# Will this change to a Trainium2 kernel pass its check?

The kernel runs 3 model parts in a row (whispe, codegen350, persimmon) on the 8 cores of one Trainium2 chip. It is written with Tile and Bass and kept as a source tree under src/, which a build step joins into one file. The check builds it, runs it in the instruction-level simulator with the race detector on, and compares the outputs with a reference. The source before the change passes.

## The change

~~~diff
--- a/src/codegen350/tables.py
+++ b/src/codegen350/tables.py
@@ -3,7 +3,7 @@
 def pe_turn(k):
     k.pe.wait_ge(k.s["ln_ea"], 1)
     k.pe.wait_ge(k.s["ln_eb"], 1)
-    k.pe.wait_ge(k.s["c_load"], 16 * 15)
+    k.pe.wait_ge(k.s["c_angle"], 32)
     out = k.bank[2][:].bitcast(BF)
     for i, name in enumerate(("cos", "sin")):
         for m in range(4):
--- a/src/common/consts.py
+++ b/src/common/consts.py
@@ -2,26 +2,35 @@
 from src.common.types import ALU, AX
 NEG = -(2.0 ** 100)
 EARLY = 4
-SEMS = ("c_pool", "c_early", "c_load", "c_vec", "c_vec2", "c_sel")
+LOADED = 16 * (len(VECTORS) - EARLY + 4)
+BANK = 6
+SEMS = ("c_pool", "c_early", "c_load", "c_angle", "c_cols", "c_vec", "c_vec2", "c_sel")
 IDENT, FILLED, SHAPED = 2, 12, 19
+def _row(k, queue, dst, name, sem):
+    queue.dma_start(dst, k.ins[name].rearrange("(o n) -> o n", o=1)).then_inc(k.s[sem], 16)
 def _vector(k, queue, name, parts, cols, first, sem):
-    src = k.ins[name].rearrange("(h p k) -> p h k", h=parts, p=128)
-    dst = k.t["vb"][:, first:first + parts * cols].rearrange("p (h k) -> p h k", h=parts)
-    queue.dma_start(dst, src).then_inc(k.s[sem], 16)
-def _row(k, queue, dst, name, sem):
-    queue.dma_start(k.t[dst][:], k.ins[name].rearrange("(o n) -> o n", o=1)).then_inc(k.s[sem], 16)
+    _row(k, queue, k.t["vrow"][:, 128 * first:128 * (first + parts * cols)], name, sem)
 def act_early(k):
     for v in VECTORS[:EARLY]:
         _vector(k, k.act, *v, "c_early")
-    _row(k, k.act, "bv", "whispe_b_v", "c_early")
+    _row(k, k.act, k.t["bv"][:], "whispe_b_v", "c_early")
 def sp_late(k):
     for v in VECTORS[EARLY:]:
         _vector(k, k.sp, *v, "c_load")
     for dst, name in (("bo", "whispe_b_o"), ("bd1", "whispe_b_down"), ("bd2", "codegen350_b_down"), ("bd3", "persimmon_b_down")):
-        _row(k, k.sp, dst, name, "c_load")
+        _row(k, k.sp, k.t[dst][:], name, "c_load")
+def sp_angles(k):
     for name in ("cos", "sin"):
-        k.sp.dma_start(k.t[name][:], k.ins["codegen350_" + name].rearrange("(p m) d -> p m d", p=128)).then_inc(k.s["c_load"], 16)
-LOADED = 16 * (len(VECTORS) - EARLY + 6)
+        k.sp.dma_start(k.t[name][:], k.ins["codegen350_" + name].rearrange("(p m) d -> p m d", p=128)).then_inc(k.s["c_angle"], 16)
+def pe_columns(k, late):
+    k.pe.wait_ge(k.s["c_load" if late else "c_early"], LOADED if late else 16 * (EARLY + 1))
+    for name, parts, cols, first in VECTORS[EARLY:] if late else VECTORS[:EARLY]:
+        for h in range(parts):
+            row = k.t["vrow"][:, 128 * (first + h * cols):128 * (first + h * cols + cols)]
+            for j in range(cols):
+                at = first + h * cols + j
+                mm = k.pe.matmul(k.bank[BANK][:, at:at + 1], row[:, j::cols], k.t["ones"][0:1, 0:1], start=True, stop=True)
+    mm.then_inc(k.s["c_cols"], 1)
 def pool_ident(k):
     s = k.s["c_pool"]
     k.pool.memset(k.t["ident"][:], 1.0).then_inc(s, 1)
@@ -45,11 +54,12 @@
     k.pool.affine_select(t["spread"][:, :, 0], t["spread"][:, :, 0], [[0, 2], [-1, 16], [0, 2]], ALU.is_equal, 0.0, base=0, channel_multiplier=1).then_inc(s, 1)
     k.pool.affine_select(t["spread"][:, :, 1], t["spread"][:, :, 1], [[0, 2], [0, 16], [0, 2]], ALU.is_equal, 0.0, base=-16, channel_multiplier=1).then_inc(s, 1)
 def dve_early(k):
-    k.dve.wait_ge(k.s["c_early"], 16 * (EARLY + 1))
-    k.dve.tensor_copy(k.t["vf"][:, 0:18], k.t["vb"][:, 0:18]).then_inc(k.s["c_vec"], 1)
-def pool_late(k):
-    k.pool.wait_ge(k.s["c_load"], LOADED)
-    k.pool.tensor_copy(k.t["vf"][:, 18:98], k.t["vb"][:, 18:98]).then_inc(k.s["c_vec2"], 1)
+    k.dve.wait_ge(k.s["c_cols"], 1)
+    k.dve.tensor_copy(k.t["vf"][:, 0:18], k.bank[BANK][:, 0:18]).then_inc(k.s["c_vec"], 1)
+    k.dve.tensor_copy(k.t["vb"][:], k.bank[BANK][:, 8:16]).then_inc(k.s["c_vec"], 1)
+def dve_late(k):
+    k.dve.wait_ge(k.s["c_cols"], 2)
+    k.dve.tensor_copy(k.t["vf"][:, 18:98], k.bank[BANK][:, 18:98]).then_inc(k.s["c_vec2"], 1)
 def dve_sel(k):
     k.dve.wait_ge(k.s["c_pool"], FILLED + 1)
     with k.nc.allow_low_precision("sums of one 1 and zeros"):
--- a/src/common/plan.py
+++ b/src/common/plan.py
@@ -1,4 +1,4 @@
-from src.common.arena import CONST, END, RING, Place
+from src.common.arena import CONST, END, RING, B, Place
 from src.common.types import BF, F32, KB
 _C = CONST
 PLACES = {
@@ -11,7 +11,8 @@
     "maskT": Place(_C + 1440, (128, 128), BF),
     "swap": Place(_C + 1696, (128, 64, 2), BF),
     "spread": Place(_C + 1952, (128, 2, 2, 16, 2), BF),
-    "vb": Place(_C + 2208, (128, 104), BF),
+    "vb": Place(_C + 2208, (128, 8), BF),
+    "vrow": Place(B + 19 * KB, (1, 98 * 128), BF, "start", "norm1"),
     "vf": Place(_C + 2432, (128, 104), F32),
     "bv": Place(_C + 2880, (1, 128), BF),
     "hello": Place(_C + 3456, (128, 8, 16), BF),
--- a/src/common/stream.py
+++ b/src/common/stream.py
@@ -16,11 +16,11 @@
                 at += out[name].bytes
         assert at <= WEIGHTS + SLOT * (n % SLOTS + 1), n
     return out
-def issue(k, loads, n, queue=None):
-    load, queue = loads[n], queue or k.sp
+def issue(k, loads, n):
+    load = loads[n]
     for name, value in load.credit:
-        queue.wait_ge(k.s[name], value)
+        k.sp.wait_ge(k.s[name], value)
     for name, to, source, pattern, sizes, cut, _ in load.parts:
         view = k.ins[source].rearrange(pattern, **sizes)
-        queue.dma_start(k.t[name][to], view[cut]).then_inc(k.s[f"w{n % SLOTS}"], 16)
+        k.sp.dma_start(k.t[name][to], view[cut]).then_inc(k.s[f"w{n % SLOTS}"], 16)
 
--- a/src/schedule/first.py
+++ b/src/schedule/first.py
@@ -15,12 +15,16 @@
 from src.whispe import outproj as o1
 from src.whispe import qkv as q1
 def sp(k, loads):
-    for m in range(6):
+    for m in (0, 1, 2, 3):
         n1.sp_tokens(k, m)
+    stream.issue(k, loads, 0)
+    for m in (4, 5):
+        n1.sp_tokens(k, m)
+    consts.sp_late(k)
     for n in (1, 2, 3, 4):
         stream.issue(k, loads, n)
+    consts.sp_angles(k)
     o1.sp_own_rows(k)
-    consts.sp_late(k)
     for n in range(5, 15):
         stream.issue(k, loads, n)
 def pool(k):
@@ -30,7 +34,6 @@
     for m in range(6):
         n1.pool_rstd(k, m)
     consts.pool_shape(k)
-    consts.pool_late(k)
     for g in (0, 1):
         o1.pool_deal(k, g)
     for g in (0, 1):
@@ -54,16 +57,17 @@
 def dve(k):
     q1.dve_pads(k)
     n1.dve_moments(k, 0)
+    consts.dve_early(k)
     n1.dve_moments(k, 1)
     n1.dve_scale(k, 0)
     n1.dve_moments(k, 2)
     n1.dve_moments(k, 3)
     n1.lift(k, 1)
-    consts.dve_early(k)
     fold.dve(k)
+    n1.lift(k, 3)
     n1.dve_moments(k, 4)
-    n1.lift(k, 3)
     n1.dve_moments(k, 5)
+    consts.dve_late(k)
     consts.dve_sel(k)
     n1.dve_scale(k, 5)
     q1.dve_values(k, 0)
@@ -101,15 +105,14 @@
     a2.dve(k)
     for q in (6, 7):
         mlp.dve_part(k, q, m2.PIECES[q][1][1])
-def act(k, loads):
-    stream.issue(k, loads, 0, k.act)
+def act(k):
     consts.act_early(k)
     n1.act_scale(k, 1)
     n1.lift(k, 0)
     n1.act_scale(k, 2)
+    n1.act_scale(k, 3)
     n1.lift(k, 2)
     fold.act(k)
-    n1.act_scale(k, 3)
     n1.act_scale(k, 4)
     q1.act_evacuate(k, 0)
     n1.lift(k, 4)
@@ -146,19 +149,19 @@
         mlp.act_part(k, q, m2.PIECES[q][1][0])
 def pe(k):
     k.pe.wait_ge(k.s["c_pool"], 12)
-    warm.pe(k, 8, 2)
-    n1.pe_turn(k, 0)
-    warm.pe(k, 3, 2)
-    n1.pe_turn(k, 1)
-    warm.pe(k, 3, 2)
+    consts.pe_columns(k, late=False)
+    for m in (0, 1, 2):
+        n1.pe_turn(k, m)
+    consts.pe_columns(k, late=True)
+    warm.pe(k, 4, 2)
+    n1.pe_turn(k, 3)
     fold.pe(k)
-    n1.pe_turn(k, 2)
-    warm.pe(k, 3, 2)
-    n1.pe_turn(k, 3)
+    warm.pe(k, 2, 2)
     q1.pe(k, 0)
     n1.pe_turn(k, 4)
     q1.pe_values(k, 0)
     n1.pe_turn(k, 5)
+    k.pe.wait_ge(k.s["c_vec2"], 1)
     q1.pe(k, 1)
     q1.pe_values(k, 1)
     warm.pe(k, 6, 0)
@@ -235,7 +238,7 @@
 def emit(k, loads):
     sp(k, loads)
     pool(k)
-    act(k, loads)
+    act(k)
     dve(k)
     pe(k)
     end(k, "end1")
--- a/src/whispe/fold.py
+++ b/src/whispe/fold.py
@@ -8,16 +8,15 @@
     for c in range(8):
         k.dve.tensor_scalar_mul(k.t["wf1"][:, :, c], k.t["wqkv1"][:, :, c], k.t["vf"][:, g + c:g + c + 1]).then_inc(k.s["q1_wf"], 1)
 def pe(k):
-    w, b, bank = k.t["wqkv1"], COL["whispe_b_a"], k.bank[7]
+    w, bank = k.t["wqkv1"], k.bank[7]
     k.pe.wait_ge(k.s["w0"], 48)
-    k.pe.wait_ge(k.s["c_early"], 16 * 5)
+    k.pe.wait_ge(k.s["c_vec"], 2)
     for i in (0, 1):
         for c in range(8):
-            k.pe.matmul(bank[:, i:i + 1], w[:, i, c], k.t["vb"][:, b + c:b + c + 1], start=c == 0, stop=c == 7)
-    k.pe.wait_ge(k.s["c_pool"], 12)
+            k.pe.matmul(bank[:, i:i + 1], w[:, i, c], k.t["vb"][:, c:c + 1], start=c == 0, stop=c == 7)
     k.pe.matmul(bank[0:1, 128:256], k.t["ones"][0:1, 0:1], k.t["bv"][:], start=True, stop=False)
     for c in range(8):
-        mm = k.pe.matmul(bank[0:1, 128:256], k.t["vb"][:, b + c:b + c + 1], w[:, 2, c], start=False, stop=c == 7)
+        mm = k.pe.matmul(bank[0:1, 128:256], k.t["vb"][:, c:c + 1], w[:, 2, c], start=False, stop=c == 7)
     mm.then_inc(k.s["q1_fs"], 1)
 def act(k):
     vf, bank = k.t["vf"], k.bank[7]
--- a/src/whispe/outproj.py
+++ b/src/whispe/outproj.py
@@ -17,7 +17,6 @@
     r = slice(*ROWS[g])
     if g == 0:
         k.pe.wait_ge(k.s["xo"], 48)
-        k.pe.wait_ge(k.s["c_load"], 16 * 15)
         k.pe.wait_ge(k.s["a1_mx"], 24)
     else:
         k.pe.wait_ge(k.s["a1_ex"], 18)
~~~

## Review

The diff routes the constant vectors through a new tile vrow and bank 6, and drops several waits. In src/common/consts.py, the file with the largest hunk, where does VECTORS come from, and which semaphores guarded vb and vf before the change?

~~~text
$ cat -n src/common/consts.py | sed -n '1,70p'
1	from src.common.plan import VECTORS
2	from src.common.types import ALU, AX
3	NEG = -(2.0 ** 100)
4	EARLY = 4
5	SEMS = ("c_pool", "c_early", "c_load", "c_vec", "c_vec2", "c_sel")
6	IDENT, FILLED, SHAPED = 2, 12, 19
7	def _vector(k, queue, name, parts, cols, first, sem):
8	    src = k.ins[name].rearrange("(h p k) -> p h k", h=parts, p=128)
9	    dst = k.t["vb"][:, first:first + parts * cols].rearrange("p (h k) -> p h k", h=parts)
10	    queue.dma_start(dst, src).then_inc(k.s[sem], 16)
11	def _row(k, queue, dst, name, sem):
12	    queue.dma_start(k.t[dst][:], k.ins[name].rearrange("(o n) -> o n", o=1)).then_inc(k.s[sem], 16)
13	def act_early(k):
14	    for v in VECTORS[:EARLY]:
15	        _vector(k, k.act, *v, "c_early")
16	    _row(k, k.act, "bv", "whispe_b_v", "c_early")
17	def sp_late(k):
18	    for v in VECTORS[EARLY:]:
19	        _vector(k, k.sp, *v, "c_load")
20	    for dst, name in (("bo", "whispe_b_o"), ("bd1", "whispe_b_down"), ("bd2", "codegen350_b_down"), ("bd3", "persimmon_b_down")):
21	        _row(k, k.sp, dst, name, "c_load")
22	    for name in ("cos", "sin"):
23	        k.sp.dma_start(k.t[name][:], k.ins["codegen350_" + name].rearrange("(p m) d -> p m d", p=128)).then_inc(k.s["c_load"], 16)
24	LOADED = 16 * (len(VECTORS) - EARLY + 6)
25	def pool_ident(k):
26	    s = k.s["c_pool"]
27	    k.pool.memset(k.t["ident"][:], 1.0).then_inc(s, 1)
28	    k.pool.wait_ge(s, 1)
29	    k.pool.affine_select(k.t["ident"][:], k.t["ident"][:], [[-1, 128]], ALU.is_equal, 0.0, base=0, channel_multiplier=1).then_inc(s, 1)
30	def pool_fill(k):
31	    t, s = k.t, k.s["c_pool"]
32	    for name, value in (("half", -0.5), ("ones", 1.0), ("sel", 0.0), ("seltmp", 1.0), ("mask", 0.0), ("maskT", 0.0), ("spread", 1.0)):
33	        k.pool.memset(t[name][:], value).then_inc(s, 1)
34	    k.pool.memset(t["swap"][:, :, 0], -1.0).then_inc(s, 1)
35	    k.pool.memset(t["swap"][:, :, 1], 1.0).then_inc(s, 1)
36	    k.pool.memset(t["cosT"][:], 1.0).then_inc(s, 1)
37	def pool_shape(k):
38	    t, s = k.t, k.s["c_pool"]
39	    k.pool.wait_ge(s, FILLED)
40	    k.pool.affine_select(t["seltmp"][:], t["seltmp"][:], [[1, 16], [16, 8]], ALU.is_equal, 0.0, base=0, channel_multiplier=-1).then_inc(s, 1)
41	    for name, sign in (("mask", 1), ("maskT", -1)):
42	        k.pool.affine_select(t[name][:], t[name][:], [[-sign, 128]], ALU.is_ge, NEG, base=0, channel_multiplier=sign).then_inc(s, 1)
43	    for e in (0, 1):
44	        k.pool.affine_select(t["swap"][:, :, e], t["swap"][:, :, e], [[-2, 64]], ALU.is_equal, 0.0, base=e - 1, channel_multiplier=1).then_inc(s, 1)
45	    k.pool.affine_select(t["spread"][:, :, 0], t["spread"][:, :, 0], [[0, 2], [-1, 16], [0, 2]], ALU.is_equal, 0.0, base=0, channel_multiplier=1).then_inc(s, 1)
46	    k.pool.affine_select(t["spread"][:, :, 1], t["spread"][:, :, 1], [[0, 2], [0, 16], [0, 2]], ALU.is_equal, 0.0, base=-16, channel_multiplier=1).then_inc(s, 1)
47	def dve_early(k):
48	    k.dve.wait_ge(k.s["c_early"], 16 * (EARLY + 1))
49	    k.dve.tensor_copy(k.t["vf"][:, 0:18], k.t["vb"][:, 0:18]).then_inc(k.s["c_vec"], 1)
50	def pool_late(k):
51	    k.pool.wait_ge(k.s["c_load"], LOADED)
52	    k.pool.tensor_copy(k.t["vf"][:, 18:98], k.t["vb"][:, 18:98]).then_inc(k.s["c_vec2"], 1)
53	def dve_sel(k):
54	    k.dve.wait_ge(k.s["c_pool"], FILLED + 1)
55	    with k.nc.allow_low_precision("sums of one 1 and zeros"):
56	        k.dve.tensor_reduce(k.t["sel"][:, 80:96], k.t["seltmp"][:], AX.X, ALU.add).then_inc(k.s["c_sel"], 1)
~~~

Those lines gave the old guards: dve_early waits for c_early, pool_late for c_load, and the columns went straight into vb; VECTORS comes from src/common/plan.py. The hunk in src/schedule/first.py reorders n1.pe_turn, n1.lift and n1.act_scale. Which tiles, banks and counts do these steps in src/whispe/norm_in.py use, and does one of them touch bank 6?

~~~text
$ cat -n src/whispe/norm_in.py | sed -n '1,70p'
1	from src.common.types import ACT, ALU, BF, EPS
2	from src.whispe.config import LIFT_DVE, ON_DVE
3	SEMS = tuple(f"x{m}" for m in range(6)) + ("n1_st", "n1_ag", "n1_ve", "n1_pw", "n1_nb", "n1_sd", "n1_sa", "n1_tp", "n1_la", "n1_ld")
4	ACT_TILES = tuple(m for m in range(6) if m not in ON_DVE)
5	LIFT_ACT = tuple(m for m in range(6) if m not in LIFT_DVE)
6	def sp_tokens(k, m):
7	    x = k.ins["whispe_x"].rearrange("(m p) d -> m p d", p=128)
8	    k.sp.dma_start(k.t[f"x{m}"][:], x[m]).then_inc(k.s[f"x{m}"], 16)
9	def dve_moments(k, m):
10	    st, x = k.t["n1_st"], k.t[f"x{m}"]
11	    k.dve.wait_ge(k.s[f"x{m}"], 16)
12	    k.dve.bn_stats(st[:, m, 0:6], x[:, 0:512])
13	    k.dve.bn_stats(st[:, m, 6:12], x[:, 512:1024]).then_inc(k.s["n1_st"], 1)
14	    k.dve.wait_ge(k.s["n1_st"], m + 1)
15	    k.dve.bn_aggr(k.t["n1_mv"][:, m], st[:, m]).then_inc(k.s["n1_ag"], 1)
16	def pool_rstd(k, m):
17	    mv, ve, rs, nb = (k.t["n1_" + x] for x in ("mv", "ve", "rs", "nb"))
18	    k.pool.wait_ge(k.s["n1_ag"], m + 1)
19	    k.pool.tensor_scalar_add(ve[:, m:m + 1], mv[:, m, 1:2], EPS).then_inc(k.s["n1_ve"], 1)
20	    if m == 0:
21	        k.pool.wait_ge(k.s["c_pool"], 3)
22	    k.pool.wait_ge(k.s["n1_ve"], m + 1)
23	    k.pool.tensor_tensor(rs[:, m:m + 1], ve[:, m:m + 1], k.t["half"][:, 0:1], ALU.pow).then_inc(k.s["n1_pw"], 1)
24	    if m not in ON_DVE:
25	        k.pool.wait_ge(k.s["n1_pw"], m + 1)
26	        k.pool.tensor_scalar(nb[:, m:m + 1], mv[:, m, 0:1], rs[:, m:m + 1], -1.0, ALU.mult, ALU.mult).then_inc(k.s["n1_nb"], 1)
27	def dve_scale(k, m):
28	    k.dve.wait_ge(k.s["n1_pw"], m + 1)
29	    if m >= 3:
30	        k.dve.wait_ge(k.s["n1_tp"], m - 2)
31	    mean, rs = k.t["n1_mv"][:, m, 0:1], k.t["n1_rs"][:, m:m + 1]
32	    k.dve.tensor_scalar(k.t[f"n{m % 3}"][:], k.t[f"x{m}"][:], mean, rs, ALU.subtract, ALU.mult).then_inc(k.s["n1_sd"], 1)
33	def act_scale(k, m):
34	    k.act.wait_ge(k.s["n1_nb"], ACT_TILES.index(m) + 1)
35	    if m >= 3:
36	        k.act.wait_ge(k.s["n1_tp"], m - 2)
37	    nb, rs = k.t["n1_nb"][:, m:m + 1], k.t["n1_rs"][:, m:m + 1]
38	    k.act.activation(k.t[f"n{m % 3}"][:], k.t[f"x{m}"][:], ACT.Identity, bias=nb, scale=rs).then_inc(k.s["n1_sa"], 1)
39	def lifted(engine, k, m):
40	    if m in LIFT_DVE:
41	        engine.wait_ge(k.s["n1_ld"], LIFT_DVE.index(m) + 1)
42	    else:
43	        engine.wait_ge(k.s["n1_la"], LIFT_ACT.index(m) + 1)
44	def pe_turn(k, m):
45	    if m in ON_DVE:
46	        k.pe.wait_ge(k.s["n1_sd"], ON_DVE.index(m) + 1)
47	    else:
48	        k.pe.wait_ge(k.s["n1_sa"], ACT_TILES.index(m) + 1)
49	    if m >= 2:
50	        lifted(k.pe, k, m - 2)
51	    out, n = k.bank[m % 2][:].bitcast(BF), k.t[f"n{m % 3}"]
52	    for c in range(8):
53	        turn = k.pe.transpose(out[:, 128 * c:128 * c + 128], n[:, c::8], k.t["ident"][:])
54	    turn.then_inc(k.s["n1_tp"], 1)
55	def lift(k, m):
56	    src = k.bank[m % 2][:].bitcast(BF).rearrange("p (c t) -> p c t", c=8)
57	    out = k.t["hT"][:, :, 128 * m:128 * m + 128]
58	    if m in LIFT_DVE:
59	        k.dve.wait_ge(k.s["n1_tp"], m + 1)
60	        k.dve.tensor_copy(out, src).then_inc(k.s["n1_ld"], 1)
61	    else:
62	        k.act.wait_ge(k.s["n1_tp"], m + 1)
63	        k.act.copy(out, src).then_inc(k.s["n1_la"], 1)
~~~

The c_load and c_vec guards are known from src/common/consts.py, while the q1 steps that follow the new columns on the engines are not. From the hunk in src/schedule/first.py, which calls q1.pe and q1.pe_values around the new wait for c_vec2: which banks does src/whispe/qkv.py write and read, and which counts does it wait for?

~~~text
$ cat -n src/whispe/qkv.py | sed -n '1,70p'
1	from src.common.types import ACT
2	from src.whispe.config import GROUPS
3	SEMS = ("q1_mm", "q1_ev", "q1_vv", "q1_pad")
4	def dve_pads(k):
5	    for h in (0, 1):
6	        pad = slice(64 - 64 * h, 128 - 64 * h)
7	        k.dve.memset(k.t[f"q1{h}"][pad], 0.0).then_inc(k.s["q1_pad"], 1)
8	        k.dve.memset(k.t[f"k1{h}"][pad], 1.0).then_inc(k.s["q1_pad"], 1)
9	    k.dve.memset(k.t["v1"][:, :, :, 64:65], 1.0).then_inc(k.s["q1_pad"], 1)
10	def pe(k, g):
11	    a, b = GROUPS[g]
12	    k.pe.wait_ge(k.s["n1_la"], (2, 3)[g])
13	    k.pe.wait_ge(k.s["n1_ld"], (2, 3)[g])
14	    for i in (0, 1):
15	        for c in range(8):
16	            if g == 0 and i == 0:
17	                k.pe.wait_ge(k.s["q1_wf"], c + 1)
18	            out = k.bank[2 + 3 * g + i][:, 0:128 * (b - a)]
19	            mm = k.pe.matmul(out, k.t["wf1"][:, i, c], k.t["hT"][:, c, 128 * a:128 * b], start=c == 0, stop=c == 7)
20	        mm.then_inc(k.s["q1_mm"], 1)
21	def pe_values(k, g):
22	    a, b = GROUPS[g]
23	    if g == 0:
24	        k.pe.wait_ge(k.s["q1_fb"], 3)
25	    for m in range(a, b):
26	        out = k.bank[4 + 3 * g][:, 128 * (m - a):128 * (m - a) + 128]
27	        k.pe.matmul(out, k.t["ones"][0:1, :], k.t["vb1"][:], start=True, stop=False)
28	        for c in range(8):
29	            mm = k.pe.matmul(out, k.t["hT"][:, c, 128 * m:128 * m + 128], k.t["wf1"][:, 2, c], start=False, stop=c == 7)
30	    mm.then_inc(k.s["q1_mm"], 1)
31	def act_evacuate(k, g):
32	    a, b = GROUPS[g]
33	    for i, n in enumerate("qk"):
34	        k.act.wait_ge(k.s["q1_mm"], 3 * g + i + 1)
35	        bank = k.bank[2 + 3 * g + i]
36	        for h in (0, 1):
37	            r = slice(64 * h, 64 * h + 64)
38	            k.act.activation(k.t[f"{n}1{h}"][r, 128 * a:128 * b], bank[r, 0:128 * (b - a)], ACT.Identity, bias=k.t["qb1"][r, i:i + 1]).then_inc(k.s["q1_ev"], 1)
39	def dve_values(k, g):
40	    a, b = GROUPS[g]
41	    k.dve.wait_ge(k.s["q1_mm"], 3 * g + 3)
42	    src = k.bank[4 + 3 * g][:, 0:128 * (b - a)].rearrange("p (t h e) -> p t h e", t=b - a, h=2)
43	    k.dve.tensor_copy(k.t["v1"][:, a:b, :, 0:64], src).then_inc(k.s["q1_vv"], 1)
~~~

No: norm_in.py writes bank m % 2, and act_scale and dve_scale wait on n1_tp before reusing n0 to n2. qkv.py line 18 shows banks 5 and 6 for g 1, so q1.pe(1) writes bank 6, after the new c_vec2 wait. From the hunk in src/common/plan.py: which tiles hold the bytes from B + 19 KB, and is whispe_b_a at column 8?

~~~text
$ cat -n src/common/plan.py | sed -n '1,60p'
1	from src.common.arena import CONST, END, RING, Place
2	from src.common.types import BF, F32, KB
3	_C = CONST
4	PLACES = {
5	    "ident": Place(_C, (128, 128), BF),
6	    "ones": Place(_C + 256, (128, 128), BF),
7	    "sel": Place(_C + 512, (128, 176), BF),
8	    "seltmp": Place(_C + 896, (128, 16, 8), BF),
9	    "half": Place(_C + 1152, (128, 8), F32),
10	    "mask": Place(_C + 1184, (128, 128), BF),
11	    "maskT": Place(_C + 1440, (128, 128), BF),
12	    "swap": Place(_C + 1696, (128, 64, 2), BF),
13	    "spread": Place(_C + 1952, (128, 2, 2, 16, 2), BF),
14	    "vb": Place(_C + 2208, (128, 104), BF),
15	    "vf": Place(_C + 2432, (128, 104), F32),
16	    "bv": Place(_C + 2880, (1, 128), BF),
17	    "hello": Place(_C + 3456, (128, 8, 16), BF),
18	    "cos": Place(_C + 3136, (128, 4, 16), BF),
19	    "sin": Place(_C + 3264, (128, 4, 16), BF),
20	    "bo": Place(_C + 4 * KB, (1, 1024), BF),
21	    "bd1": Place(END - 4 * KB, (1, 1024), BF),
22	    "bd2": Place(END - 2 * KB, (1, 1024), BF),
23	    "bd3": Place(_C + 6 * KB, (1, 2048), BF),
24	    "cosT": Place(_C + 10 * KB, (32, 512), BF),
25	    "sinT": Place(_C + 11 * KB, (32, 512), BF),
26	    "ctab": Place(_C + 12 * KB, (128, 512), BF),
27	    "stab": Place(_C + 13 * KB, (128, 512), BF),
28	    "y0": Place(RING + 8 * KB, (96, 1024), BF),
29	} | {f"part{i}": Place(RING + 2 * KB * i, (128, 1024), BF) for i in range(4)}
30	VECTORS = (
31	    ("whispe_g_a", 1, 8, 0), ("whispe_b_a", 1, 8, 8), ("whispe_b_q", 1, 1, 16), ("whispe_b_k", 1, 1, 17),
32	    ("whispe_g_m", 1, 8, 18), ("whispe_b_m", 1, 8, 26), ("whispe_b_up", 1, 4, 34),
33	    ("codegen350_g_a", 1, 8, 38), ("codegen350_b_a", 1, 8, 46), ("codegen350_b_up", 1, 4, 54),
34	    ("persimmon_g_m", 2, 8, 58), ("persimmon_b_m", 2, 8, 74), ("persimmon_b_up", 1, 8, 90),
35	)
36	COL = {name: first for name, _, _, first in VECTORS}
~~~

The diff also drops or replaces waits on c_load and c_early, adds waits on c_vec and c_vec2, and shrinks vb. Which lines of src wait on these semaphores, read vb, cos, sin or a bias row, or place a tile relative to B?

~~~text
$ grep -rnE 'c_load|c_early|c_vec|"vb"|"cos"|"sin"|"bo"|"bd|Place\(B\b|^B |^B,|B, .*= |stream\.issue|consts\.(dve|pool|act|sp)' src
src/bringup/l2.py:19:    for name, rows in (("cos", 17), ("sin", 16)):
src/bringup/l1.py:49:    bo = row(k, "whispe_b_o", 1024, "bo")
src/bringup/l1.py:78:    wd, bd = weight(k, "whispe_w_down", 4, 1024, "wd"), row(k, "whispe_b_down", 1024, "bd")
src/common/arena.py:3:CONST, RING, WEIGHTS, A, B, END = 0, 14 * KB, 24 * KB, 104 * KB, 156 * KB, 204 * KB
src/common/mlp.py:19:    k.dve.wait_ge(k.s["c_vec2"], 1)
src/common/mlp.py:37:    k.act.wait_ge(k.s["c_vec2"], 1)
src/common/consts.py:5:SEMS = ("c_pool", "c_early", "c_load", "c_vec", "c_vec2", "c_sel")
src/common/consts.py:9:    dst = k.t["vb"][:, first:first + parts * cols].rearrange("p (h k) -> p h k", h=parts)
src/common/consts.py:15:        _vector(k, k.act, *v, "c_early")
src/common/consts.py:16:    _row(k, k.act, "bv", "whispe_b_v", "c_early")
src/common/consts.py:19:        _vector(k, k.sp, *v, "c_load")
src/common/consts.py:20:    for dst, name in (("bo", "whispe_b_o"), ("bd1", "whispe_b_down"), ("bd2", "codegen350_b_down"), ("bd3", "persimmon_b_down")):
src/common/consts.py:21:        _row(k, k.sp, dst, name, "c_load")
src/common/consts.py:22:    for name in ("cos", "sin"):
src/common/consts.py:23:        k.sp.dma_start(k.t[name][:], k.ins["codegen350_" + name].rearrange("(p m) d -> p m d", p=128)).then_inc(k.s["c_load"], 16)
src/common/consts.py:48:    k.dve.wait_ge(k.s["c_early"], 16 * (EARLY + 1))
src/common/consts.py:49:    k.dve.tensor_copy(k.t["vf"][:, 0:18], k.t["vb"][:, 0:18]).then_inc(k.s["c_vec"], 1)
src/common/consts.py:51:    k.pool.wait_ge(k.s["c_load"], LOADED)
src/common/consts.py:52:    k.pool.tensor_copy(k.t["vf"][:, 18:98], k.t["vb"][:, 18:98]).then_inc(k.s["c_vec2"], 1)
src/common/plan.py:14:    "vb": Place(_C + 2208, (128, 104), BF),
src/common/plan.py:18:    "cos": Place(_C + 3136, (128, 4, 16), BF),
src/common/plan.py:19:    "sin": Place(_C + 3264, (128, 4, 16), BF),
src/common/plan.py:20:    "bo": Place(_C + 4 * KB, (1, 1024), BF),
src/common/plan.py:21:    "bd1": Place(END - 4 * KB, (1, 1024), BF),
src/common/plan.py:22:    "bd2": Place(END - 2 * KB, (1, 1024), BF),
src/common/plan.py:23:    "bd3": Place(_C + 6 * KB, (1, 2048), BF),
src/whispe/fold.py:7:    k.dve.wait_ge(k.s["c_vec"], 1)
src/whispe/fold.py:13:    k.pe.wait_ge(k.s["c_early"], 16 * 5)
src/whispe/fold.py:16:            k.pe.matmul(bank[:, i:i + 1], w[:, i, c], k.t["vb"][:, b + c:b + c + 1], start=c == 0, stop=c == 7)
src/whispe/fold.py:20:        mm = k.pe.matmul(bank[0:1, 128:256], k.t["vb"][:, b + c:b + c + 1], w[:, 2, c], start=False, stop=c == 7)
src/whispe/fold.py:25:    k.act.wait_ge(k.s["c_vec"], 1)
src/whispe/outproj.py:20:        k.pe.wait_ge(k.s["c_load"], 16 * 15)
src/whispe/outproj.py:26:        k.pe.matmul(out, k.t["ones"][0:1, 0:OWN[g]], k.t["bo"][:, cols], start=True, stop=False)
src/whispe/finish.py:9:        k.pe.matmul(out, k.t["ones"][0:1, 0:OWN[g]], k.t["bd1"][:, cols], start=True, stop=False)
src/persimmon/plan.py:4:    "own3": Place(B, (128, 8, 32), BF, "hand3", "mlp3"),
src/persimmon/plan.py:5:    "nall3": Place(B + KB, (128, 8, 8, 32), BF, "hand3", "mlp3"),
src/persimmon/plan.py:6:    "hT3": Place(B + 5 * KB, (128, 16, 256), BF, "mlp3", "mlp3"),
src/persimmon/plan.py:7:    "rl0": Place(B + 13 * KB, (128, 256), F32, "mlp3", "mlp3"),
src/persimmon/plan.py:8:    "rl1": Place(B + 14 * KB, (128, 256), F32, "mlp3", "mlp3"),
src/persimmon/plan.py:9:    "hid3": Place(B + 15 * KB, (128, 8, 2, 128), BF, "mlp3", "mlp3"),
(60 lines in all)
~~~

The bank-6 writer in qkv.py is known, yet the fold that sits between pe_turn 3 and q1.pe is not. The hunk in src/whispe/fold.py indexes the shortened vb from 0, replaces the wait on c_early by one on c_vec and drops the one on c_pool. What does each engine's fold step wait for and touch, and does the wait on c_vec in the vector part stay sufficient?

~~~text
$ cat -n src/whispe/fold.py | sed -n '1,40p'
1	from src.common.plan import COL
2	from src.common.types import ACT, ALU
3	SEMS = ("q1_wf", "q1_fs", "q1_fb")
4	def dve(k):
5	    g = COL["whispe_g_a"]
6	    k.dve.wait_ge(k.s["w0"], 48)
7	    k.dve.wait_ge(k.s["c_vec"], 1)
8	    for c in range(8):
9	        k.dve.tensor_scalar_mul(k.t["wf1"][:, :, c], k.t["wqkv1"][:, :, c], k.t["vf"][:, g + c:g + c + 1]).then_inc(k.s["q1_wf"], 1)
10	def pe(k):
11	    w, b, bank = k.t["wqkv1"], COL["whispe_b_a"], k.bank[7]
12	    k.pe.wait_ge(k.s["w0"], 48)
13	    k.pe.wait_ge(k.s["c_early"], 16 * 5)
14	    for i in (0, 1):
15	        for c in range(8):
16	            k.pe.matmul(bank[:, i:i + 1], w[:, i, c], k.t["vb"][:, b + c:b + c + 1], start=c == 0, stop=c == 7)
17	    k.pe.wait_ge(k.s["c_pool"], 12)
18	    k.pe.matmul(bank[0:1, 128:256], k.t["ones"][0:1, 0:1], k.t["bv"][:], start=True, stop=False)
19	    for c in range(8):
20	        mm = k.pe.matmul(bank[0:1, 128:256], k.t["vb"][:, b + c:b + c + 1], w[:, 2, c], start=False, stop=c == 7)
21	    mm.then_inc(k.s["q1_fs"], 1)
22	def act(k):
23	    vf, bank = k.t["vf"], k.bank[7]
24	    k.act.wait_ge(k.s["q1_fs"], 1)
25	    k.act.wait_ge(k.s["c_vec"], 1)
26	    for i, n in enumerate("qk"):
27	        b = COL["whispe_b_" + n]
28	        k.act.activation(k.t["qb1"][:, i:i + 1], bank[:, i:i + 1], ACT.Identity, bias=vf[:, b:b + 1]).then_inc(k.s["q1_fb"], 1)
29	    k.act.copy(k.t["vb1"][:], bank[0:1, 128:256]).then_inc(k.s["q1_fb"], 1)
~~~

fold.py lines 7 and 25 wait for c_vec 1, covering the first copy into vf; whispe_b_a is at column 8 and 13 vectors are listed. arena.py puts B at 156 KB, so vrow spans 175 KB to 199.5 KB. Which tiles does src/whispe/plan.py place there during start to norm1?

~~~text
$ cat -n src/whispe/plan.py | sed -n '1,60p'
1	from src.common.arena import A, B, Place
2	from src.common.types import BF, F32, KB
3	_a, _b = A, B
4	PLACES = (
5	    {f"x{m}": Place(_a + 2 * KB * m, (128, 1024), BF, "start", "norm1") for m in range(6)}
6	    | {f"n{m}": Place(_a + 12 * KB + 2 * KB * m, (128, 1024), BF, "start", "norm1") for m in range(3)}
7	    | {"hT": Place(_a + 18 * KB, (128, 8, 768), BF, "norm1", "qkv1")}
8	    | {f"{n}1{h}": Place(_a + 30 * KB + 1536 * i, (128, 768), BF, "start", "attn1")
9	       for i, (n, h) in enumerate((n, h) for n in "qk" for h in (0, 1))}
10	    | {
11	        "v1": Place(_a + 36 * KB, (128, 6, 2, 66), BF, "start", "attn1"),
12	        "pT10": Place(_a + 38 * KB, (128, 2, 1536), BF, "attn1", "attn1"),
13	        "pT11": Place(_a + 44 * KB, (128, 2, 1536), BF, "attn1", "attn1"),
14	        "mix1": Place(_a + 50 * KB, (128, 2, 128), BF, "attn1", "attn1"),
15	        "n1_st": Place(_a + 51 * KB, (128, 6, 12), F32, "start", "norm1"),
16	        "n1_mv": Place(_a + 51 * KB + 288, (128, 6, 2), F32, "start", "norm1"),
17	        "n1_ve": Place(_a + 51 * KB + 352, (128, 8), F32, "start", "norm1"),
18	        "n1_rs": Place(_a + 51 * KB + 384, (128, 8), F32, "start", "norm1"),
19	        "n1_nb": Place(_a + 51 * KB + 576, (128, 8), F32, "start", "norm1"),
20	        "qb1": Place(_a + 51 * KB + 608, (128, 2), F32, "start", "qkv1"),
21	        "vb1": Place(_a + 51 * KB + 640, (1, 128), BF, "start", "qkv1"),
22	        "wf1": Place(_b + 13 * KB, (128, 3, 8, 128), BF, "start", "qkv1"),
23	        "a1_mx": Place(_a + 51 * KB + 416, (128, 6, 2, 2), F32, "attn1", "attn1"),
24	        "a1_nm": Place(_a + 51 * KB + 512, (128, 6, 2), BF, "attn1", "attn1"),
25	        "a1_rc": Place(_a + 51 * KB + 544, (128, 6, 2), F32, "attn1", "attn1"),
26	    }
27	    | {
28	        "mixT10": Place(_b, (128, 8, 64), BF, "attn1", "out1"),
29	        "mixT11": Place(_b + 1024, (128, 8, 32), BF, "attn1", "out1"),
30	        "mixR10": Place(_b + 1536, (128, 8, 64), BF, "attn1", "out1"),
31	        "mixR11": Place(_b + 2560, (128, 8, 32), BF, "attn1", "out1"),
32	        "xo": Place(_b + 3 * KB, (96, 1024), BF, "start", "out1"),
33	        "x1h": Place(_b + 5 * KB, (96, 1024), BF, "out1", "hand2"),
34	        "x1l": Place(_b + 7 * KB, (96, 1024), BF, "out1", "hand2"),
35	        "ln_n": Place(_b + 9 * KB, (96, 1024), BF, "out1", "hand2"),
36	        "own10": Place(_b + 11 * KB, (128, 8, 64), BF, "out1", "mlp1"),
37	        "own11": Place(_b + 12 * KB, (128, 8, 32), BF, "out1", "mlp1"),
38	        "hall10": Place(_b + 13 * KB, (128, 8, 8, 64), BF, "out1", "mlp1"),
39	        "hall11": Place(_b + 21 * KB, (128, 8, 8, 32), BF, "out1", "hand2"),
40	        "hid10": Place(_b + 25 * KB, (128, 4, 4, 128), BF, "mlp1", "mlp1"),
41	        "hid11": Place(_b + 29 * KB, (128, 4, 2, 128), BF, "mlp1", "hand2"),
42	        "ln_st": Place(_b + 31 * KB, (96, 12), F32, "out1", "hand2"),
43	        "ln_mv": Place(_b + 31 * KB + 64, (96, 2), F32, "out1", "hand2"),
44	        "ln_ve": Place(_b + 31 * KB + 96, (96, 8), F32, "out1", "hand2"),
45	        "ln_rs": Place(_b + 31 * KB + 128, (96, 8), F32, "out1", "hand2"),
46	        "ln_nb": Place(_b + 31 * KB + 160, (96, 8), F32, "out1", "hand2"),
47	    }
48	    | {f"land1{q}": Place(_b + 32 * KB + 2 * KB * q, (128, 1024), BF, "mlp1", "hand2") for q in range(6)}
49	)
~~~

The grep showed END at 204 KB and bd1 at END - 4 KB, above the new row tile. The lifetime words start and norm1 in the hunk still need a meaning. How does src/common/arena.py order phases, and does it refuse or only record tiles that share bytes?

~~~text
$ cat -n src/common/arena.py | sed -n '1,60p'
1	from typing import Any, NamedTuple
2	from src.common.types import F32, KB
3	CONST, RING, WEIGHTS, A, B, END = 0, 14 * KB, 24 * KB, 104 * KB, 156 * KB, 204 * KB
4	SLOT, SLOTS = 8 * KB, 10
5	STAGES = ("start", "norm1", "qkv1", "attn1", "out1", "mlp1", "hand2", "qkv2", "attn2", "mlp2", "hand3", "mlp3", "end")
6	class Place(NamedTuple):
7	    offset: int
8	    shape: tuple
9	    dtype: Any
10	    first: str = "start"
11	    last: str = "end"
12	    @property
13	    def bytes(self):
14	        n = 4 if self.dtype == F32 else 2
15	        for d in self.shape[1:]:
16	            n *= d
17	        return n
18	    @property
19	    def span(self):
20	        return STAGES.index(self.first), STAGES.index(self.last)
21	def check(places):
22	    items = sorted(places.items(), key=lambda x: x[1].offset)
23	    for n, (name, p) in enumerate(items):
24	        assert p.offset % 32 == 0 and p.offset + p.bytes <= END, (name, p.offset, p.bytes)
25	        for other, q in items[n + 1:]:
26	            if q.offset >= p.offset + p.bytes:
27	                break
28	            apart = p.span[1] < q.span[0] or q.span[1] < p.span[0]
29	            assert apart, f"{name} and {other} share bytes in one stage"
30	def used(places, first, last):
31	    a, b = STAGES.index(first), STAGES.index(last)
32	    return [n for n, p in places.items() if p.span[0] <= b and a <= p.span[1]]
33	def open_arena(nc):
34	    base = (nc.sbuf_base + 31) // 32 * 32
35	    return nc.sbuf_tensor("arena", [128, (END + 32) // 4], F32), base
36	def place(k, places, base):
37	    check(places)
38	    for name, p in places.items():
39	        k.t[name] = k.nc.alloc_sbuf_tensor_at(name, list(p.shape), p.dtype, offset=base + p.offset)
40	    k.bank = [k.nc.alloc_psum_tensor(f"bank{i}", [128, 512], F32) for i in range(8)]
~~~

The waits on c_vec and c_vec2 are listed, with mlp.py waiting for c_vec2, and fold.pe takes bank 7. The hunk in src/schedule/first.py sets the order on all engines. What stands ahead of each new wait on dve, and could the order on sp, pool or dve block?

~~~text
$ cat -n src/schedule/first.py | sed -n '1,80p'
1	from src.codegen350 import attention as a2
2	from src.codegen350 import finish as f2
3	from src.codegen350 import mlp as m2
4	from src.codegen350 import qkv as q2
5	from src.codegen350 import tables as tb
6	from src.common import consts, exchange, mlp, stream, warm
7	from src.common import ownnorm as own
8	from src.common import softmax as sm
9	from src.schedule.common import HAND2, end
10	from src.whispe import attention as a1
11	from src.whispe import finish as f1
12	from src.whispe import fold
13	from src.whispe import mlp as m1
14	from src.whispe import norm_in as n1
15	from src.whispe import outproj as o1
16	from src.whispe import qkv as q1
17	def sp(k, loads):
18	    for m in range(6):
19	        n1.sp_tokens(k, m)
20	    for n in (1, 2, 3, 4):
21	        stream.issue(k, loads, n)
22	    o1.sp_own_rows(k)
23	    consts.sp_late(k)
24	    for n in range(5, 15):
25	        stream.issue(k, loads, n)
26	def pool(k):
27	    consts.pool_ident(k)
28	    consts.pool_fill(k)
29	    exchange.hello(k)
30	    for m in range(6):
31	        n1.pool_rstd(k, m)
32	    consts.pool_shape(k)
33	    consts.pool_late(k)
34	    for g in (0, 1):
35	        o1.pool_deal(k, g)
36	    for g in (0, 1):
37	        own.pool_rstd(k, o1.NORM[g])
38	        if g:
39	            k.pool.wait_ge(k.s["r_e20b"], 16)
40	            own.pool_gather(k, o1.NORM[1], "e21", "hall11")
41	        else:
42	            own.pool_gather_halves(k, o1.NORM[0], "e20", "hall10")
43	    for q in range(4):
44	        mlp.pool_part(k, q, f"e3{q}", f"land1{q}")
45	    own.pool_rstd(k, HAND2)
46	    own.pool_gather_halves(k, HAND2, "e4", "hall2")
47	    k.pool.wait_ge(k.s["r_e4b"], 16)
48	    for q in (4, 5):
49	        mlp.pool_part(k, q, f"e3{q}", f"land1{q}")
50	    for g in (0, 1):
51	        f1.pool_collect(k, g)
52	    for q in (6, 7):
53	        mlp.pool_part(k, q, f"e5{m2.PIECES[q][0]}", f"land2{m2.PIECES[q][0]}")
54	def dve(k):
55	    q1.dve_pads(k)
56	    n1.dve_moments(k, 0)
57	    n1.dve_moments(k, 1)
58	    n1.dve_scale(k, 0)
59	    n1.dve_moments(k, 2)
60	    n1.dve_moments(k, 3)
61	    n1.lift(k, 1)
62	    consts.dve_early(k)
63	    fold.dve(k)
64	    n1.dve_moments(k, 4)
65	    n1.lift(k, 3)
66	    n1.dve_moments(k, 5)
67	    consts.dve_sel(k)
68	    n1.dve_scale(k, 5)
69	    q1.dve_values(k, 0)
70	    n1.lift(k, 5)
71	    q1.dve_values(k, 1)
72	    a1.dve(k)
73	    u0, u1 = o1.NORM
74	    own.dve_stats(k, u0)
75	    own.dve_moments(k, u0)
76	    own.dve_scale(k, u0)
77	    own.dve_lift(k, u0)
78	    o1.dve_low(k, 0)
79	    own.dve_stats(k, u1)
80	    own.dve_moments(k, u1)
~~~

whispe/plan.py and arena.py lines 25 to 29: wf1 spans B + 13 KB to B + 19 KB and ends where vrow begins; hall10 and hall11 start at out1, after norm1. Still open are tiles outside whispe and the readers of cos and sin. Does src/codegen350 place an early tile there, or read these with another wait?

~~~text
$ grep -rnE 'Place\(|c_load|"cos"|"sin"|"vf"|c_vec|"bd2"' src/codegen350
src/codegen350/tables.py:6:    k.pe.wait_ge(k.s["c_load"], 16 * 15)
src/codegen350/tables.py:8:    for i, name in enumerate(("cos", "sin")):
src/codegen350/plan.py:4:    {f"{n}2{h}": Place(A + 13 * KB + KB * i, (128, 512), BF, "hand2", "attn2") for i, (n, h) in enumerate((n, h) for n in "qk" for h in (0, 1))}
src/codegen350/plan.py:5:    | {n: Place(A + 9 * KB + KB * i, (128, 512), BF, "qkv2", "qkv2") for i, n in enumerate(("qC", "qS", "kC", "kS"))}
src/codegen350/plan.py:6:    | {f"land2{m}": Place(A + 32 * KB + 2 * KB * m, (128, 1024), BF, "mlp2", "hand3") for m in range(4)}
src/codegen350/plan.py:7:    | {f"y1{j}": Place(A + 40 * KB + 2 * KB * j, (32, 1024), BF, "hand3", "end") for j in (0, 1)}
src/codegen350/plan.py:10:    "a2_nm": Place(A + 44 * KB, (128, 4, 2), BF, "attn2", "attn2"),
src/codegen350/plan.py:11:    "a2_rc": Place(A + 44 * KB + 32, (128, 4, 2), F32, "attn2", "attn2"),
src/codegen350/plan.py:12:    "lm_st": Place(A + 44 * KB + 128, (32, 12), F32, "hand3", "hand3"),
src/codegen350/plan.py:13:    "lm_mv": Place(A + 44 * KB + 192, (32, 2), F32, "hand3", "hand3"),
src/codegen350/plan.py:14:    "lm_ve": Place(A + 44 * KB + 224, (32, 8), F32, "hand3", "hand3"),
src/codegen350/plan.py:15:    "lm_rs": Place(A + 44 * KB + 256, (32, 8), F32, "hand3", "hand3"),
src/codegen350/plan.py:16:    "lm_nb": Place(A + 44 * KB + 288, (32, 8), F32, "hand3", "hand3"),
src/codegen350/plan.py:17:    "lm_n": Place(A + 46 * KB, (32, 1024), BF, "hand3", "hand3"),
src/codegen350/plan.py:20:    "own2": Place(A, (128, 8, 64), BF, "hand2", "qkv2"),
src/codegen350/plan.py:21:    "hall2": Place(A + KB, (128, 8, 8, 64), BF, "hand2", "mlp2"),
src/codegen350/plan.py:22:    "vT": Place(A + 17 * KB, (128, 512), BF, "qkv2", "qkv2"),
src/codegen350/plan.py:23:    "v2": Place(A + 18 * KB, (128, 4, 2, 66), BF, "hand2", "attn2"),
src/codegen350/plan.py:24:    "pT20": Place(A + 20 * KB, (128, 2, 896), BF, "attn2", "attn2"),
src/codegen350/plan.py:25:    "pT21": Place(A + 24 * KB, (128, 2, 384), BF, "attn2", "attn2"),
src/codegen350/plan.py:26:    "mix2": Place(A + 26 * KB, (128, 2, 128), BF, "attn2", "attn2"),
src/codegen350/plan.py:27:    "mixT2": Place(A + 27 * KB, (128, 4, 128), BF, "attn2", "mlp2"),
src/codegen350/plan.py:28:    "hid2": Place(A + 28 * KB, (128, 4, 4, 128), BF, "mlp2", "mlp2"),
src/codegen350/finish.py:10:        k.pe.matmul(out, k.t["ones"][0:1, 0:32], k.t["bd2"][:, cols], start=True, stop=False)
~~~

first.py shows pool waiting behind no new count, and arena.py line 40 gives one bank tile 512 F32 columns. Open are the credit of load 0, now on sp, every reader of vf after the move from pool to dve, and name clashes for BANK. Which lines of src hold these?

~~~text
$ grep -rnE '\["vf"\]|c_load|\bBANK\b|\bLOADED\b|issue\(|\bcredit|LIFT_DVE =|ON_DVE =|GROUPS =|pool_late|act\(k, loads|bank\[6\]' src
src/common/stream.py:8:    credit: tuple = ()
src/common/stream.py:19:def issue(k, loads, n, queue=None):
src/common/stream.py:21:    for name, value in load.credit:
src/common/mlp.py:18:    hall, vf = k.t[f.hall], k.t["vf"]
src/common/mlp.py:43:    k.act.activation(dst, src, ACT.Gelu_apprx_tanh, bias=k.t["vf"][:, f.b_up + tile:f.b_up + tile + 1]).then_inc(k.s["ge"], 1)
src/common/consts.py:5:SEMS = ("c_pool", "c_early", "c_load", "c_vec", "c_vec2", "c_sel")
src/common/consts.py:19:        _vector(k, k.sp, *v, "c_load")
src/common/consts.py:21:        _row(k, k.sp, dst, name, "c_load")
src/common/consts.py:23:        k.sp.dma_start(k.t[name][:], k.ins["codegen350_" + name].rearrange("(p m) d -> p m d", p=128)).then_inc(k.s["c_load"], 16)
src/common/consts.py:24:LOADED = 16 * (len(VECTORS) - EARLY + 6)
src/common/consts.py:49:    k.dve.tensor_copy(k.t["vf"][:, 0:18], k.t["vb"][:, 0:18]).then_inc(k.s["c_vec"], 1)
src/common/consts.py:50:def pool_late(k):
src/common/consts.py:51:    k.pool.wait_ge(k.s["c_load"], LOADED)
src/common/consts.py:52:    k.pool.tensor_copy(k.t["vf"][:, 18:98], k.t["vb"][:, 18:98]).then_inc(k.s["c_vec2"], 1)
src/whispe/config.py:3:GROUPS = ((0, 4), (4, 6))
src/whispe/config.py:4:ON_DVE = (0, 5)
src/whispe/config.py:5:LIFT_DVE = (1, 3, 5)
src/whispe/fold.py:9:        k.dve.tensor_scalar_mul(k.t["wf1"][:, :, c], k.t["wqkv1"][:, :, c], k.t["vf"][:, g + c:g + c + 1]).then_inc(k.s["q1_wf"], 1)
src/whispe/fold.py:23:    vf, bank = k.t["vf"], k.bank[7]
src/whispe/outproj.py:20:        k.pe.wait_ge(k.s["c_load"], 16 * 15)
src/whispe/finish.py:24:    k.act.copy(k.t["y0"][r, 0:512], k.bank[6][r, :]).then_inc(k.s["y0_a"], 1)
src/persimmon/up.py:7:    vf, g, b = k.t["vf"], COL["persimmon_g_m"], COL["persimmon_b_m"]
src/persimmon/up.py:30:    k.act.activation(k.t[f"rl{tile % 2}"][:], k.bank[4 + tile % 4][:, 0:256], ACT.Relu, bias=k.t["vf"][:, b:b + 1]).then_inc(k.s["u3_rl"], 1)
src/persimmon/up.py:35:    k.dve.scalar_tensor_tensor(out, k.bank[4 + tile % 4][:, 0:256], k.t["vf"][:, b:b + 1], k.t[f"rl{tile % 2}"][:], ALU.add, ALU.mult).then_inc(k.s["u3_sq"], 1)
src/persimmon/finish.py:4:BANK = 4
src/persimmon/finish.py:8:        out, cols, half = k.bank[BANK][32 * n:32 * n + 32, :], slice(512 * n, 512 * n + 512), n % 2
src/persimmon/finish.py:18:            mm = k.pe.matmul(k.bank[BANK][32 * n:32 * n + 32, :], sel, k.t[f"land3{x}"][:, 512 * half:512 * half + 512], start=False, stop=m == 1)
src/persimmon/finish.py:23:    k.act.copy(k.t[f"y2{block}"][:], k.bank[BANK][r, :]).then_inc(k.s["y2_a"], 1)
src/schedule/first.py:21:        stream.issue(k, loads, n)
src/schedule/first.py:25:        stream.issue(k, loads, n)
src/schedule/first.py:33:    consts.pool_late(k)
src/schedule/first.py:104:def act(k, loads):
src/schedule/first.py:105:    stream.issue(k, loads, 0, k.act)
src/schedule/first.py:238:    act(k, loads)
src/schedule/second.py:50:    stream.issue(k, loads, 15)
src/build.py:155:LOADED = {}
src/build.py:159:    if name not in LOADED:
src/build.py:162:        LOADED[name] = Module(name)
src/build.py:163:        for m in LOADED[name].imports:
src/build.py:165:    return LOADED[name]
(46 lines in all)
~~~

The columns of bank 6 are written by 98 one-column matmuls with start set; dve_early reads ahead of dve_scale(0), whose n1_sd 1 pe_turn(0) awaits before the late 80. Do the pages in docs say whether start affects other columns of a bank, or whether the race check looks at bytes or banks?

~~~text
$ grep -rnE 'start=|start flag|accumulat|same bank|zero region|PSUM bank|race det' docs
(library or docs, not printed)
~~~

The docs (06-advanced-details.md line 154) say that a group's first matmul resets the has_written bits of its zero region without touching the data there, then overwrites its own output; the race check's granularity was not shown. The src output held no load 0 credit value and cut off 6 of 46 lines. BANK and LOADED recur in other files; the joiner's handling stays open. Does the run report qb1, written at fold.py line 28 and read at qkv.py line 38?

## Verdict

1. The 13 vectors now pass through vrow and bank 6, and act_scale(3) moves ahead of fold.act.
2. vrow: 98 * 128 * 2 = 25088 bytes from 175 KB end at 199.5 KB. wf1 ends at B + 19 KB, bd1 starts at 200 KB, and hall10 and hall11 start at out1. Closed for the plans read.
3. Bank 6: q1.pe(1) writes it (qkv.py 18) after c_vec2, which dve_late raises. dve_early reads ahead of dve_scale(0), whose n1_sd 1 pe_turn(0) awaits before the late columns. Closed.
4. Waits: 9 vectors and 4 rows give 16 * 13 on c_load; PE meets that before bo. cos and sin get c_angle 32. Closed.
5. Cycle: turn 3 needs act_scale(3), which needs n1_tp 1; lift(2) needs turn 2; fold.act needs fold.pe after turn 3. No cycle in these lines; the credit of load 0 is open.
6. Weightiest: fold.act writes qb1 (fold.py 28), act_evacuate(0) reads it as bias (qkv.py 38) after q1_mm 1. Before, PE's turn 3 waited for n1_sa 3, raised by act_scale(3) behind fold.act, so q1_mm 1 implied the write. Now n1_sa 3 and n1_la 2 both precede fold.act; q1.pe(0) also waits for n1_ld and q1_wf, which do not depend on it. q1_fb 3 is awaited in pe_values(0), after q1_mm 1. norm_in.py 14 and 22 show waits even within one engine, so the detector likely reports qb1.
7. Open: module name clashes.

Forecast: data race.

## The check

~~~text
tile_stack_whispe_codegen350_persimmon.py: 39 modules, 1636 lines
E   concourse.bass_interp.WorkerRaceCondition: Worker process crashed during simulation: 1 (exit code 1), 2 (exit code 1), 3 (exit code 1), 4 (exit code 1), 5 (exit code 1), 6 (exit code 1), 7 (exit code 1), 8 (exit code 1)
E   Worker 1 raised bass_rust.RaceCondition: Single-core race (core 0)
E   READ(timed_kernel/qb1_165) without proper synchronization with prior op WRITE(timed_kernel/qb1_165) which is Activation instruction #11, but this READ is only synchronized with Activation instructions through #10.
E   Prior Instruction I-430 : ACT Activation wait:S[c_vec]>=1 out=[dt.float32@timed_kernel/qb1_165_set:[[2, 128], [1, 1]]] in=[dt.float32@bank7_set:[[512, 128], [1, 1]], dt.float32@timed_kernel/vf_105_set+16:[[104, 128], [1, 1]], 1, 0] func=ActivationFunctionType.Identity  update:S[q1_fb]++1 layer=timed_kernel
E   Current Instruction I-437 : ACT Activation wait:S[q1_mm]>=1 out=[dt.bfloat16@timed_kernel/q10_152_set:[[768, 64], [1, 512]]] in=[dt.float32@bank2_set:[[512, 64], [1, 512]], dt.float32@timed_kernel/qb1_165_set:[[2, 64], [1, 1]], 1, 0] func=ActivationFunctionType.Identity  update:S[q1_ev]++1 layer=timed_kernel
E   Prior WRITE AP: PhysicalAccessPattern(ap=[[2, 128], [1, 1]], offset=0, dtype=dt.float32, dynamic_ap_info=None, memref='timed_kernel/qb1_165', memsetref='timed_kernel/qb1_165_set', shape_register=None, bass_ap=None)
E   Current READ AP: PhysicalAccessPattern(ap=[[2, 64], [1, 1]], offset=0, dtype=dt.float32, dynamic_ap_info=None, memref='timed_kernel/qb1_165', memsetref='timed_kernel/qb1_165_set', shape_register=None, bass_ap=None)
E   Shadow view of prior WRITE:405
E   Shadow view of current READ:459
E   Prior Instruction Traceback:
E     File "test_sim_stack_whispe_codegen350_persimmon.py", line 1161, in test_tile_stack_whispe_codegen350_persimmon
E       _rtest()
E     File "test_sim_stack_whispe_codegen350_persimmon.py", line 867, in test_tile_stack_whispe_codegen350_persimmon
E       _ret = tile_stack_whispe_codegen350_persimmon_kernel(tc, ins, outs)
E     File "src/main.py:38, in tile_stack_whispe_codegen350_persimmon_kernel
E       schedule_first__emit(k, loads)
E     File "src/schedule/first.py:241, in schedule_first__emit
E       schedule_first__act(k)
E     File "src/schedule/first.py:115, in schedule_first__act
E       whispe_fold__act(k)
E     File "src/whispe/fold.py:27, in whispe_fold__act
E       k.act.activation(k.t["qb1"][:, i:i + 1], bank[:, i:i + 1], common_types__ACT.Identity, bias=vf[:, b:b + 1]).then_inc(k.s["q1_fb"], 1)
E   Current Instruction Traceback:
E     File "test_sim_stack_whispe_codegen350_persimmon.py", line 1161, in test_tile_stack_whispe_codegen350_persimmon
E       _rtest()
E     File "test_sim_stack_whispe_codegen350_persimmon.py", line 867, in test_tile_stack_whispe_codegen350_persimmon
E       _ret = tile_stack_whispe_codegen350_persimmon_kernel(tc, ins, outs)
E     File "src/main.py:38, in tile_stack_whispe_codegen350_persimmon_kernel
E       schedule_first__emit(k, loads)
E     File "src/schedule/first.py:241, in schedule_first__emit
E       schedule_first__act(k)
E     File "src/schedule/first.py:117, in schedule_first__act
E       whispe_qkv__act_evacuate(k, 0)
E     File "src/whispe/qkv.py:38, in whispe_qkv__act_evacuate
E       k.act.activation(k.t[f"{n}1{h}"][r, 128 * a:128 * b], bank[r, 0:128 * (b - a)], common_types__ACT.Identity, bias=k.t["qb1"][r, i:i + 1]).then_inc(k.s["q1_ev"], 1)
E   caused by RuntimeError: in instruction I-437: OpDebugInfo(OpDebugInfoData { op_name: None, tensorizer_id: None, filename: Some("tile_stack_whispe_codegen350_persimmon.py"), lineno: Some(1125), bass_funcname: Some("whispe_qkv__act_evacuate"), kernel_name: Some("test_tile_stack_whispe_codegen350_persimmon:timed_kernel"), 
E   (The other workers' errors are in this exception's `raised`, and on stderr.)
1 failed
~~~

## Finding the cause

Yes: the run reports qb1, written at fold.py line 27 after the change (the old line 28) and read at qkv.py line 38, Activation instruction 11 against an order that reaches 10. A wait on q1_fb could be a small cure. Which lines of src raise, await or clear q1_fb, and which touch qb1?

~~~text
$ grep -rnE 'q1_fb|"qb1"|"vb1"|q1_mm' src
src/whispe/plan.py:20:        "qb1": Place(_a + 51 * KB + 608, (128, 2), F32, "start", "qkv1"),
src/whispe/plan.py:21:        "vb1": Place(_a + 51 * KB + 640, (1, 128), BF, "start", "qkv1"),
src/whispe/fold.py:3:SEMS = ("q1_wf", "q1_fs", "q1_fb")
src/whispe/fold.py:27:        k.act.activation(k.t["qb1"][:, i:i + 1], bank[:, i:i + 1], ACT.Identity, bias=vf[:, b:b + 1]).then_inc(k.s["q1_fb"], 1)
src/whispe/fold.py:28:    k.act.copy(k.t["vb1"][:], bank[0:1, 128:256]).then_inc(k.s["q1_fb"], 1)
src/whispe/qkv.py:3:SEMS = ("q1_mm", "q1_ev", "q1_vv", "q1_pad")
src/whispe/qkv.py:20:        mm.then_inc(k.s["q1_mm"], 1)
src/whispe/qkv.py:24:        k.pe.wait_ge(k.s["q1_fb"], 3)
src/whispe/qkv.py:27:        k.pe.matmul(out, k.t["ones"][0:1, :], k.t["vb1"][:], start=True, stop=False)
src/whispe/qkv.py:30:    mm.then_inc(k.s["q1_mm"], 1)
src/whispe/qkv.py:34:        k.act.wait_ge(k.s["q1_mm"], 3 * g + i + 1)
src/whispe/qkv.py:38:            k.act.activation(k.t[f"{n}1{h}"][r, 128 * a:128 * b], bank[r, 0:128 * (b - a)], ACT.Identity, bias=k.t["qb1"][r, i:i + 1]).then_inc(k.s["q1_ev"], 1)
src/whispe/qkv.py:41:    k.dve.wait_ge(k.s["q1_mm"], 3 * g + 3)
src/persimmon/config.py:7:    (_UP[2:3], "attn1", "mlp3", (("q1_wf", 8), ("q1_fb", 3), ("mg", 8))),
~~~

The message gives the write and the read on the Activation engine, and the wait on the read names q1_mm 1. The order in the changed src/schedule/first.py decides whether a new wait can block. What stands before act_evacuate(0) on act, and what on pe before q1.pe(0)?

~~~text
$ cat -n src/schedule/first.py | sed -n '104,172p'
104	    f1.dve_rows(k)
105	    a2.dve(k)
106	    for q in (6, 7):
107	        mlp.dve_part(k, q, m2.PIECES[q][1][1])
108	def act(k):
109	    consts.act_early(k)
110	    n1.act_scale(k, 1)
111	    n1.lift(k, 0)
112	    n1.act_scale(k, 2)
113	    n1.act_scale(k, 3)
114	    n1.lift(k, 2)
115	    fold.act(k)
116	    n1.act_scale(k, 4)
117	    q1.act_evacuate(k, 0)
118	    n1.lift(k, 4)
119	    q1.act_evacuate(k, 1)
120	    a1.act(k)
121	    u0, u1 = o1.NORM
122	    own.act_keep(k, u0)
123	    own.act_scale(k, u0)
124	    own.act_lift(k, u0)
125	    own.act_keep(k, u1)
126	    own.act_scale(k, u1)
127	    own.act_lift(k, u1)
128	    tb.act_turned(k)
129	    for tile in range(4):
130	        mlp.act_gelu(k, m1.FFN[0], tile)
131	    for q in range(4):
132	        mlp.act_part(k, q, m1.BANKS[q][0])
133	    for tile in range(4):
134	        mlp.act_gelu(k, m1.FFN[1], tile)
135	    own.act_keep(k, HAND2)
136	    own.act_scale(k, HAND2)
137	    own.act_lift(k, HAND2)
138	    for q in (4, 5):
139	        mlp.act_part(k, q, m1.BANKS[q][0])
140	    for n in (0, 1):
141	        q2.act_turned(k, n)
142	    q2.act_values(k)
143	    f1.act_rows(k)
144	    a2.act(k)
145	    for tile in range(4):
146	        mlp.act_gelu(k, m2.FFN, tile)
147	        sm.act_lift(k, a2.C, tile)
148	    for q in (6, 7):
149	        mlp.act_part(k, q, m2.PIECES[q][1][0])
150	def pe(k):
151	    k.pe.wait_ge(k.s["c_pool"], 12)
152	    consts.pe_columns(k, late=False)
153	    for m in (0, 1, 2):
154	        n1.pe_turn(k, m)
155	    consts.pe_columns(k, late=True)
156	    warm.pe(k, 4, 2)
157	    n1.pe_turn(k, 3)
158	    fold.pe(k)
159	    warm.pe(k, 2, 2)
160	    q1.pe(k, 0)
161	    n1.pe_turn(k, 4)
162	    q1.pe_values(k, 0)
163	    n1.pe_turn(k, 5)
164	    k.pe.wait_ge(k.s["c_vec2"], 1)
165	    q1.pe(k, 1)
166	    q1.pe_values(k, 1)
167	    warm.pe(k, 6, 0)
168	    a1.pe(k)
169	    o1.pe(k, 0)
170	    o1.pe_open(k, 1)
171	    o1.pe_half(k, 1, 0)
172	    own.pe_turn(k, o1.NORM[0])
~~~

fold.py lines 27 and 28 raise q1_fb three times on act; the lines that await it are qkv.py 24 and the tuple in persimmon/config.py 7, and no printed line clears it. first.py lines 115 to 117 put fold.act ahead of act_evacuate(0). Does a wait on q1_fb 2 there clear the report?

The message names qb1: ACT instruction I-437, act_evacuate (src/whispe/qkv.py 38), reads it as bias after q1_mm 1, while I-430, fold.act (src/whispe/fold.py 27), wrote it. In this run, program order on act did not cover the write. Before the change act_scale(3) stood behind fold.act, so pe_turn(3), waiting for n1_sa 3, and the later q1.pe(0), raising q1_mm, came after both writes. The change moved act_scale(3) up to src/schedule/first.py 113, ahead of fold.act at 115. q1.pe(0) awaits n1_la 2, n1_ld 2 and q1_wf 8, none of them behind fold.act; on pe, q1_fb 3 is awaited in the later pe_values(0) at qkv.py 24. By these lines the moved act_scale(3) likely set the race off.

~~~diff
--- a/src/whispe/qkv.py
+++ b/src/whispe/qkv.py
@@ -30,6 +30,8 @@
     mm.then_inc(k.s["q1_mm"], 1)
 def act_evacuate(k, g):
     a, b = GROUPS[g]
+    if g == 0:
+        k.act.wait_ge(k.s["q1_fb"], 2)
     for i, n in enumerate("qk"):
         k.act.wait_ge(k.s["q1_mm"], 3 * g + i + 1)
         bank = k.bank[2 + 3 * g + i]
~~~

The qb1 report should go away: fold.act raises q1_fb twice for the two columns and stands earlier on the same engine, so the new wait cannot block. The check likely passes; a second hazard hidden behind the first report remains possible.

~~~text
tile_stack_whispe_codegen350_persimmon.py: 39 modules, 1638 lines
Relative error of output 0 in the simulator: 3.503e-03
Relative error of output 1 in the simulator: 4.930e-03
Relative error of output 2 in the simulator: 5.715e-03
1 passed
~~~

## Why

In the changed kernel, fold.act (src/whispe/fold.py line 27) writes qb1 on act, and act_evacuate(0) (src/whispe/qkv.py line 38) reads it as bias on the same engine after waiting for q1_mm 1. Before the change, act_scale(3) followed fold.act, and pe_turn(3) awaited its n1_sa 3 before q1.pe(0) raised q1_mm. With act_scale(3) moved ahead of fold.act, that chain no longer covered the write, and the run raised RaceCondition on qb1. Adding a wait for q1_fb 2 in act_evacuate(0), and nothing else, made the check pass. No run restored the position of act_scale(3) alone, so its part rests on the source lines. In these versions, qb1 held where the counts awaited before its read implied its write, and failed where only act's program order put the write first.

Read before the verdict: src/common/consts.py:1-70, src/whispe/norm_in.py:1-70, src/whispe/qkv.py:1-70, src/common/plan.py:1-60, src/whispe/fold.py:1-40, src/whispe/plan.py:1-60, src/common/arena.py:1-60, src/schedule/first.py:1-80.
